# Will this change to a Trainium2 kernel pass its check?

The kernel runs 3 model parts in a row (bertb, ebf, cerebras) on the 8 cores of one Trainium2 chip. It is written with Tile and Bass and kept as a source tree under src/, which a build step joins into one file. The check builds it, runs it in the instruction-level simulator with the race detector on, and compares the outputs with a reference. The source before the change passes.

## The change

~~~diff
--- a/src/bertb/ffn.py
+++ b/src/bertb/ffn.py
@@ -1,7 +1,7 @@
 from src.bertb.config import LOC, WIDE
 from src.bertb.plan import B_DOWN, B_O
 from src.common import stream
-from src.common.mm import accumulate, pair
+from src.common.mm import accumulate, pair, warm
 from src.common.types import ACT
 from src.common.vec import column
 COLS = (slice(0, 64), slice(64, WIDE))
@@ -29,6 +29,7 @@
             accumulate(nc, ps, [(t["ones"][:, 0:m], t["rows0"][:, B_O + 384 * b : B_O + 384 * b + 384])], start=False, stop=False)
     for w in wo:
         stream.arrived(nc.tensor, s, w)
+    warm(k, 1, 12)
     nc.tensor.wait_ge(s.rx["mix0a"], 16)
     nc.tensor.wait_ge(s.rx["mix0b"], 16)
     nc.tensor.wait_ge(s.pool, n.pool)
--- a/src/bertb/norms.py
+++ b/src/bertb/norms.py
@@ -1,6 +1,6 @@
 from src.bertb.config import EPS
 from src.common import norm, transpose
-from src.common.mm import cols, halves, pair
+from src.common.mm import cols, halves, pair, warm
 from src.common.types import ALU
 from src.common.vec import column
 def stats0(k, n, ps, shift):
@@ -28,6 +28,7 @@
     stats0(k, n._replace(dve=n.dve + 4, pool=n.pool + 2), x0, True)
     nc.scalar.wait_ge(s.dve, n.dve + 8)
     norm.normalize(nc, s, t["zhat0"][:], x0, t["stat"], 128, 0)
+    warm(k, 1, 5)
     nc.tensor.wait_ge(s.dve, n.dve + 4)
     transpose.to_psum(nc, s, k.arena, t["zhat1"], t["ident"], 120, (4, 5))
     outs = [t["x1T"][:, c, 64:184] for c in range(6)]
@@ -35,6 +36,7 @@
     transpose.out_dve(nc, s, k.arena, outs, gain, bias, 120, 4)
     nc.scalar.wait_ge(s.pe, n.pe + 2)
     transpose.out_act(nc, s, k.arena, outs, gain, bias, 120, 5)
+    warm(k, 1, 7)
     nc.tensor.wait_ge(s.act, n.act + 1)
     for c in range(3):
         op = nc.tensor.transpose(k.arena.bank16(6 + c // 2, 128, 128, 128 * (c % 2)), t["zhat0"][:, 128 * c : 128 * c + 128], t["ident"][:])
--- a/src/cerebras/mlp.py
+++ b/src/cerebras/mlp.py
@@ -1,7 +1,7 @@
 from src.cerebras.config import COLS, EPS, T
 from src.cerebras.plan import B_DOWN
 from src.common import exchange, norm, stream
-from src.common.mm import accumulate, cols
+from src.common.mm import accumulate, cols, warm
 from src.common.types import ACT, ALU, F32
 from src.common.vec import column
 BANKS = (0, 5, 6, 7)
@@ -19,6 +19,7 @@
         nc.vector.wait_ge(s.pool, n.pool + 2 * i + 2)
         rows = t["xhat4"][:, i, :].rearrange("p (r c) -> p r c", r=8)
         nc.vector.tensor_scalar(rows, t["row_all"][:, :, i, 0:COLS], col(norm.MEAN), col(norm.RSTD), ALU.subtract, ALU.mult).then_inc(s.dve, 1)
+        warm(k, 1, (14, 6)[i])
         nc.tensor.wait_ge(s.dve, dve + 2)
         src = lambda c: k.arena.bank16(BANKS[2 * i + (c >= ON_DVE)], 128, 128, 128 * (c - ON_DVE if c >= ON_DVE else c))
         for c in range(12):
@@ -76,6 +77,7 @@
     nc.tensor.wait_ge(s.act, n.act)
     bias = (t["ones"][:, 0:128], t["rows2"][:, B_DOWN : B_DOWN + COLS])
     accumulate(nc, ps, [(t["ident"][:], t["row_own"][:, i, 0:COLS]), bias], stop=False)
+    warm(k, 2, (8, 4)[i])
     nc.tensor.wait_ge(s.rx["sum2" + "ab"[i]], 16)
     accumulate(nc, ps, [(t["ident"][:], t["sum_all"][:, r, i, :]) for r in range(8)], start=False).then_inc(s.pe, 1)
     nc.vector.wait_ge(s.pe, n.pe + 1)
--- a/src/cerebras/out.py
+++ b/src/cerebras/out.py
@@ -1,7 +1,7 @@
 from src.cerebras.config import COLS, head_a
 from src.cerebras.plan import B_O
 from src.common import exchange, stream
-from src.common.mm import accumulate
+from src.common.mm import accumulate, warm
 from src.common.types import F32
 def emit(k, n):
     nc, s, t = k.nc, k.s, k.t
@@ -11,6 +11,7 @@
     for i in range(2):
         accumulate(nc, bank(i), [(t["ident"][:], t["xs2"][:, i, :]), (t["ones"][:, 0:128], t["rows2"][:, B_O : B_O + COLS])], stop=False)
     stream.arrived(nc.tensor, s, w)
+    warm(k, 7, 8)
     for i in range(2):
         nc.tensor.wait_ge(s.rx["mix2a" if i == 0 else "mix2b"], 16)
         heads = [(t["mix_all"][:, 2 * j + i, 128:256], w.tensor[:, 3 * j + 1, :]) for j in range(4)]
--- a/src/cerebras/project.py
+++ b/src/cerebras/project.py
@@ -1,7 +1,7 @@
 from src.cerebras.config import SCALE, T
 from src.cerebras.plan import B_V
 from src.common import stream
-from src.common.mm import accumulate, cols
+from src.common.mm import accumulate, cols, warm
 from src.common.types import ACT, ALU
 from src.common.vec import column
 def gains(k, n):
@@ -25,6 +25,7 @@
         accumulate(nc, k.arena.bank(bank + a, 128, T), [(w.tensor[:, c, 128 * a : 128 * a + 128], t["hT"][:, c, :]) for c in range(12)]).then_inc(s.pe, 1)
 def emit(k, n):
     nc, s, t = k.nc, k.s, k.t
+    warm(k, 7, 14)
     nc.tensor.wait_ge(s.dve, n.dve)
     nc.tensor.wait_ge(s.act, n.act)
     bk, bq = cols(t["vec"], column("cerebras_b_k"), 2), cols(t["vec"], column("cerebras_b_q"), 2)
--- a/src/common/mm.py
+++ b/src/common/mm.py
@@ -4,6 +4,9 @@
         if after and i == 0:
             op.wait_op(after[0], after[1], "sem-ge")
     return op
+def warm(k, bank, n):
+    for _ in range(n):
+        k.nc.tensor.matmul(k.arena.bank(bank, 128, 512), k.t["ident"][:], k.t["ones"][:], start=True, stop=True)
 def pair(arena, bank, m):
     return arena.bank(bank, m, 1024).rearrange("p (b x) -> p b x", b=2)[:, :, 0:384]
 def halves(ap):
--- a/src/ebf/attend.py
+++ b/src/ebf/attend.py
@@ -65,10 +65,8 @@
     accumulate(nc, ps, [(t["probT"][:, h % 2, g, :], t["value_all"][:, g, HEAD * h : HEAD * h + HEAD]) for g in range(6)]).then_inc(att["av"], 1)
 def emit(k, n):
     nc, s, att, t = k.nc, k.s, k.s.att, k.t
-    nc.tensor.wait_ge(s.act, n.act)
-    nc.vector.memset(t["prob"][96:128], 0.0).then_inc(s.dve, 1)
-    nc.scalar.wait_ge(s.dve, n.dve + 1)
-    nc.tensor.wait_ge(s.dve, n.dve + 1)
+    nc.tensor.wait_ge(s.act, n.act - 5)
+    nc.scalar.wait_ge(s.pool, n.pool - 2)
     score(k, n, 0)
     score(k, n, 1)
     exponential(k, n, 0)
@@ -77,29 +75,32 @@
             exponential(k, n, h + 1)
         if h + 2 < HEADS:
             score(k, n, h + 2)
-        if h == 1:
-            conv.taps(k, n.pe, n.dve + 1, 0, 7)
+        if h == 0:
+            nc.tensor.wait_ge(s.dve, n.dve - 9)
+        elif h == 1:
+            nc.tensor.wait_ge(s.act, n.act)
+            conv.taps(k, n.pe, n.dve, 0, 7)
         elif h == 3:
-            conv.taps(k, n.pe + 2, n.dve + 2, 1, 7)
+            conv.taps(k, n.pe + 2, n.dve + 1, 1, 7)
         elif h == 5:
-            conv.taps(k, n.pe + 3, n.dve + 3, 2, 7)
+            conv.taps(k, n.pe + 3, n.dve + 2, 2, 7)
         elif h == 7:
-            conv.project(k, n.pe + 4, n.dve + 4, 0, 7)
+            conv.project(k, n.pe + 4, n.dve + 3, 0, 7)
         turn(k, n, h)
         copy(k, n, h)
         if h == 8:
-            nc.tensor.wait_ge(s.dve, n.dve + 7)
+            nc.tensor.wait_ge(s.dve, n.dve + 6)
         if h:
             product(k, n, h - 1)
     product(k, n, HEADS - 1)
     sums = t["max_sum"][:, 12:24]
     nc.vector.wait_ge(att["ex"], ATT["ex"] + HEADS)
     nc.vector.reciprocal(sums, sums).then_inc(s.dve, 1)
-    nc.vector.wait_ge(s.dve, n.dve + 8)
+    nc.vector.wait_ge(s.dve, n.dve + 7)
     nc.vector.wait_ge(att["av"], ATT["av"] + HEADS)
     mix = k.arena.bank(6, LOC, 768).rearrange("p (h e) -> p h e", h=HEADS)
     each = sums.unsqueeze(2).broadcast_to([LOC, HEADS, HEAD])
     nc.vector.tensor_tensor(t["mixn"][0:LOC, :].rearrange("p (h e) -> p h e", h=HEADS), mix, each, ALU.mult).then_inc(s.dve, 1)
-    conv.project(k, n.pe + 6, n.dve + 9, 1, 5)
-    return n._replace(pe=n.pe + 7, dve=n.dve + 12)
+    conv.project(k, n.pe + 6, n.dve + 8, 1, 5)
+    return n._replace(pe=n.pe + 7, dve=n.dve + 11)
 
--- a/src/ebf/gate.py
+++ b/src/ebf/gate.py
@@ -18,7 +18,7 @@
         if h % 6 == 0:
             stream.arrived(nc.tensor, s, w)
         if i < 4:
-            nc.tensor.wait_ge(s.dve, n.dve)
+            nc.tensor.wait_ge(s.dve, n.dve - 6)
             nc.tensor.wait_ge(s.act, n.act)
         ps, free = k.arena.bank(i % 4, 128, LOC), (s.act, n.act + i - 3) if i >= 4 else None
         weights = lambda c: w.tensor[:, c, 128 * (h % 6) : 128 * (h % 6) + 128]
@@ -29,6 +29,7 @@
     return n._replace(pe=n.pe + 26, act=n.act + 24, dve=n.dve + 5, pool=n.pool + 1)
 def sum_channels(k, n):
     k.nc.tensor.wait_ge(k.s.act, n.act + 12)
+    k.nc.tensor.wait_ge(k.s.dve, n.dve)
     ones = k.t["ones"][:, 0:128]
     accumulate(k.nc, k.arena.bank(4, 128, LOC), [(ones, k.t["uT"][:, c, :]) for c in range(12)]).then_inc(k.s.pe, 1)
 def everywhere(stat):
--- a/src/ebf/hand.py
+++ b/src/ebf/hand.py
@@ -1,5 +1,5 @@
 from src.common import exchange, norm
-from src.common.mm import halves
+from src.common.mm import halves, warm
 from src.ebf.config import EPS
 def emit(k, n):
     nc, s, t = k.nc, k.s, k.t
@@ -12,6 +12,7 @@
     nc.vector.wait_ge(s.act, n.act)
     norm.stats(nc, s, n.dve, n.pool, halves(x), t["stat"], m, 0, EPS, t["par"], shift=False)
     norm.apply(nc, s, n.dve + 3, n.pool + 2, t["xhat3"][:], x, t["stat"], m, 0)
+    warm(k, 1, 8)
     nc.tensor.wait_ge(s.dve, n.dve + 4)
     for c in range(6):
         op = nc.tensor.transpose(k.arena.bank16(0, 128, m, m * c), t["xhat3"][:, 128 * c : 128 * c + 128], t["ident"][0:m, 0:m])
--- a/src/ebf/mlp.py
+++ b/src/ebf/mlp.py
@@ -1,5 +1,5 @@
 from src.common import norm, stream, transpose
-from src.common.mm import accumulate, cols, halves, pair
+from src.common.mm import accumulate, cols, halves, pair, warm
 from src.common.types import ACT
 from src.common.vec import column
 from src.ebf.config import D, EPS, OWN
@@ -12,6 +12,7 @@
     norm.apply(nc, s, n.dve + 3, n.pool + 2, halves(t["xhat2"][:]), x, t["stat"], OWN, 0)
     nc.scalar.wait_ge(s.dve, n.dve + 4)
     nc.scalar.copy(halves(t["x2"][:]), x).then_inc(s.act, 1)
+    warm(k, 2, 8)
     nc.tensor.wait_ge(s.dve, n.dve + 4)
     transpose.to_psum(nc, s, k.arena, t["xhat2"], t["ident"], OWN, (0, 1))
     outs = [t["h2T"][:, c, :] for c in range(6)]
--- a/src/ebf/norm_in.py
+++ b/src/ebf/norm_in.py
@@ -1,5 +1,5 @@
 from src.common import norm, transpose
-from src.common.mm import cols, halves
+from src.common.mm import cols, halves, warm
 from src.common.vec import column
 from src.ebf.config import EPS, LOC
 def emit(k, n):
@@ -8,6 +8,7 @@
     nc.vector.wait_ge(s.dve, n.dve)
     norm.stats(nc, s, n.dve, n.pool, halves(x), t["stat"], LOC, 16, EPS, t["par"], shift=False)
     norm.apply(nc, s, n.dve + 3, n.pool + 2, t["xhat"][:], x, t["stat"], LOC, 16)
+    warm(k, 5, 16)
     nc.tensor.wait_ge(s.dve, n.dve + 4)
     transpose.to_psum(nc, s, k.arena, t["xhat"], t["ident"], LOC, (0, 1))
     nc.vector.wait_ge(s.pe, n.pe + 1)
--- a/src/ebf/taps.py
+++ b/src/ebf/taps.py
@@ -22,10 +22,12 @@
     k.nc.gpsimd.tensor_copy(k.t["sel"][:, 0:OWN].rearrange("p (g q) -> p g q", g=3), own(k.t["ident"][0:LOC, 0:LOC])).then_inc(k.s.pool, 1)
     return n._replace(pool=n.pool + 5)
 def late_pads(k, n):
+    k.nc.gpsimd.memset(k.t["prob"][96:128], 0.0).then_inc(k.s.pool, 1)
     k.nc.gpsimd.wait_ge(k.s.dve, n.dve)
+    k.nc.gpsimd.wait_ge(k.s.pool, n.pool + 1)
     for name in ("mT", "hid1T"):
         k.nc.gpsimd.memset(k.t[name][:, :, OWN:], 0.0).then_inc(k.s.pool, 1)
-    return n._replace(pool=n.pool + 2)
+    return n._replace(pool=n.pool + 3)
 def diagonals(k, out, first, taps):
     t, shape = k.t, [128, taps, 128]
     for c in range(12):
~~~

## Review

The diff adds warm, which writes a whole PSUM bank through nc.tensor.matmul and bumps no semaphore, reading ident and ones, and it calls warm on banks 1, 2, 5 and 7. Which lines of src/ place PSUM accesses by bank number, so that the live tenant of each warmed bank can be named?

~~~text
$ grep -rnE 'bank(16)?\(|pair\(|BANKS|to_psum\(|out_dve\(|out_act\(|"prob"|def emit\(' src
src/ebf/norm_in.py:5:def emit(k, n):
src/ebf/norm_in.py:12:    transpose.to_psum(nc, s, k.arena, t["xhat"], t["ident"], LOC, (0, 1))
src/ebf/norm_in.py:18:        transpose.out_dve(nc, s, k.arena, outs, gain, bias, LOC, 0)
src/ebf/norm_in.py:19:        transpose.out_act(nc, s, k.arena, outs, gain, bias, LOC, 1)
src/ebf/hand.py:4:def emit(k, n):
src/ebf/hand.py:17:        op = nc.tensor.transpose(k.arena.bank16(0, 128, m, m * c), t["xhat3"][:, 128 * c : 128 * c + 128], t["ident"][0:m, 0:m])
src/ebf/hand.py:20:    nc.vector.tensor_copy(t["hand_own"][:].rearrange("p c q -> p (c q)"), k.arena.bank16(0, 128, 6 * m)).then_inc(s.dve, 1)
src/ebf/mlp.py:9:    x = pair(k.arena, 4, OWN)
src/ebf/mlp.py:16:    transpose.to_psum(nc, s, k.arena, t["xhat2"], t["ident"], OWN, (0, 1))
src/ebf/mlp.py:20:    transpose.out_dve(nc, s, k.arena, outs, gain, bias, OWN, 0)
src/ebf/mlp.py:22:    transpose.out_act(nc, s, k.arena, outs, gain, bias, OWN, 1)
src/ebf/mlp.py:33:        ps, free = k.arena.bank(h % 4, 128, OWN), (s.act, n.act + h - 3) if h >= 4 else None
src/ebf/mlp.py:42:        ps = pair(k.arena, 6, 128)[:, b]
src/ebf/mlp.py:52:            op = accumulate(nc, pair(k.arena, 6, 128)[:, b], [(t["hid1T"][:, h, :], w.tensor[:, h % 6, 384 * b : 384 * b + 384])], start=False, stop=h == 11)
src/ebf/mlp.py:56:    nc.vector.tensor_copy(t["y1"][:, 0:384], pair(k.arena, 6, OWN)[:, 0]).then_inc(s.dve, 1)
src/ebf/mlp.py:58:    nc.scalar.copy(t["y1"][:, 384:], pair(k.arena, 6, OWN)[:, 1]).then_inc(s.act, 1)
src/ebf/project.py:16:        ps = k.arena.bank(2 + m % 2, 128, LOC)
src/ebf/project.py:35:        ps = pair(k.arena, 6, 128)[:, b]
src/ebf/project.py:40:    nc.vector.tensor_copy(t["value_own"][:, 0:384], pair(k.arena, 6, OWN)[:, 0]).then_inc(s.dve, 1)
src/ebf/project.py:42:    nc.scalar.copy(t["value_own"][:, 384:], pair(k.arena, 6, OWN)[:, 1]).then_inc(s.act, 1)
src/ebf/project.py:64:        ps, free = k.arena.bank(6 + m % 2, 128, LOC), (s.act, n.act + m - 1) if m >= 2 else None
src/ebf/merge.py:13:        op = nc.tensor.transpose(k.arena.bank16(c // 3, 128, LOC, LOC * (c % 3)), t["mixn"][0:LOC, 128 * c : 128 * c + 128], t["ident"][0:LOC, 0:LOC])
src/ebf/merge.py:18:    nc.vector.tensor_copy(flat(0), k.arena.bank16(0, 128, 3 * LOC)).then_inc(s.dve, 1)
src/ebf/merge.py:20:    nc.scalar.copy(flat(1), k.arena.bank16(1, 128, 3 * LOC)).then_inc(s.act, 1)
src/ebf/merge.py:26:        ps = k.arena.bank(2 + m % 4, 128, MID)
src/ebf/merge.py:41:def emit(k, n):
src/ebf/merge.py:46:        ps = pair(k.arena, 4, 128)[:, b]
src/ebf/merge.py:53:            op = accumulate(nc, k.arena.bank(g, 128, OWN, OWN * (c % 4)), [(t["dg3"][:, c, j, :], x[:, :, j : j + 32]) for j in range(3)])
src/ebf/merge.py:58:            nc.scalar.copy(out, k.arena.bank(g, 128, 4 * OWN).rearrange("p (c q) -> p c q", c=4)).then_inc(s.act, 1)
src/ebf/merge.py:61:            nc.vector.tensor_copy(out, k.arena.bank(g, 128, 4 * OWN).rearrange("p (c q) -> p c q", c=4)).then_inc(s.dve, 1)
src/ebf/merge.py:70:            op = accumulate(nc, pair(k.arena, 4, 128)[:, b], [(t["mT"][:, c, :], w[:, 384 * b : 384 * b + 384])], start=False, stop=c == 11)
src/ebf/gate.py:23:        ps, free = k.arena.bank(i % 4, 128, LOC), (s.act, n.act + i - 3) if i >= 4 else None
src/ebf/gate.py:33:    accumulate(k.nc, k.arena.bank(4, 128, LOC), [(ones, k.t["uT"][:, c, :]) for c in range(12)]).then_inc(k.s.pe, 1)
src/ebf/gate.py:39:    nc.vector.tensor_scalar(t["mean_g"][:], k.arena.bank(4, 128, LOC), 1.0 / CH, None, ALU.mult).then_inc(s.dve, 1)
src/ebf/gate.py:47:    var = k.arena.bank(5, LOC, 1)
src/ebf/gate.py:58:    accumulate(nc, k.arena.bank(4, 128, LOC), [(t["ones_f"][0:LOC, :], t["diag_g"][:])]).then_inc(s.pe, 1)
src/ebf/gate.py:60:    nc.vector.tensor_tensor(t["cT"][:], t["cT"][:], everywhere(k.arena.bank(4, 128, LOC)), ALU.mult).then_inc(s.dve, 1)
src/ebf/plan.py:42:            ("prob", [128, 2, D], BF16, 29344),
src/ebf/conv.py:11:        op = accumulate(nc, k.arena.bank(bank, 128, MID, MID * (c % 4)), [(t["dg7"][:, c, j, :], u[:, :, j : j + NEAR]) for j in range(TAPS)])
src/ebf/conv.py:16:    conv = k.arena.bank(bank, 128, 4 * MID).rearrange("p (c g q) -> p c g q", c=4, g=3)
(116 lines in all)
~~~

The list is capped at 40 of 116 lines, so the tenants of banks in bertb and cerebras remain unshown; it does show prob placed at offset 29344 on line 42 of src/ebf/plan.py. The diff moves the memset of prob to gpsimd in late_pads, earlier than before. Which tiles of src/ebf/plan.py share bytes with prob?

~~~text
$ cat -n src/ebf/plan.py | sed -n '1,80p'
1	from concourse import bass
2	from src.bertb import plan as before
3	from src.common import arena as A
4	from src.common.stream import Unit, by_chunks
5	from src.common.types import BF16, F32
6	from src.ebf.config import D, LOC, MID, OWN
7	PE_NORM = before.PE_END
8	PE_KEYS = PE_NORM + 2
9	PE_VALUES = PE_KEYS + 6
10	PE_GATE = PE_VALUES + 2
11	PE_QUERIES = PE_GATE + 26
12	PE_SCALE = PE_QUERIES + 6
13	PE_ATTEND = PE_SCALE + 1
14	PE_PROJECT = PE_ATTEND + 7
15	PE_MERGE = PE_PROJECT + 8
16	PE_NORM_M = PE_MERGE + 4
17	PE_UP = PE_NORM_M + 2
18	PE_DOWN = PE_UP + 12
19	PE_HAND = PE_DOWN + 1
20	PE_END = PE_HAND + 1
21	B_V, B_MERGE, B_DOWN = 0, 768, 1536
22	PB = 1552
23	def tensors(arena):
24	    diagonals = A.table(arena, A.DIAG, A.WORK, [("dg7", [128, 12, 7, 128], BF16, 0), ("dg3", [128, 12, 3, 128], BF16, 21504)])
25	    return diagonals | A.table(
26	        arena, A.WORK, A.END,
27	        [
28	            ("rows1", [128, 2304], BF16, 0),
29	            ("mixn", [128, D], BF16, 4608),
30	            ("mixT1", [128, 6, LOC], BF16, 6144),
31	            ("aT", [128, 12, LOC], BF16, 9632),
32	            ("uT", [128, 12, LOC], BF16, 12512),
33	            ("cT", [128, 12, LOC], BF16, 15392),
34	            ("sq", [128, 12, LOC], BF16, 18272),
35	            ("mean_g", [128, LOC], F32, 21152),
36	            ("var_g", [LOC, 2], F32, 21632),
37	            ("diag_g", [LOC, LOC], F32, 27840),
38	            ("gated", [128, 12, MID], BF16, 22112),
39	            ("pairT", [128, 12, MID], BF16, 24576),
40	            ("mT", [128, 12, 128], BF16, 15392),
41	            ("ones_f", [128, 128], F32, 27328),
42	            ("prob", [128, 2, D], BF16, 29344),
43	            ("probT", [128, 2, 6, 128], BF16, 32416),
44	            ("key_all", [128, 8, 6, OWN], BF16, 35648),
45	            ("value_all", [128, 6, D], BF16, 44864),
46	            ("xhat", [LOC, D], BF16, 54080),
47	            ("haT", [128, 6, LOC], BF16, 55616),
48	            ("hgT", [128, 6, LOC], BF16, 57056),
49	            ("key_own", [128, 6, OWN], BF16, 58496),
50	            ("value_own", [OWN, D], BF16, 59648),
51	            ("qT", [128, 6, 128], BF16, 61184),
52	            ("x2", [OWN, D], BF16, 65792),
53	            ("xhat2", [OWN, D], BF16, 67328),
54	            ("h2T", [128, 6, OWN], BF16, 68864),
55	            ("hid1T", [128, 12, 128], BF16, 18464),
56	            ("y1", [OWN, D], BF16, 61184),
57	            ("hand_all", [128, 8, 6, 32], BF16, 62720),
58	            ("max_sum", [LOC, 24], F32, 28320),
59	            ("sel", [LOC, 128], BF16, 27040),
60	            ("ha_own", [128, 6, 128], BF16, 68672),
61	            ("xhat3", [32, D], BF16, 54080),
62	            ("hand_own", [128, 6, 32], BF16, 58496),
63	        ],
64	    )
65	def units(ins, pbpad, pid):
66	    w = lambda name, c0, c1: ins[f"ebf_w_{name}"][:, c0:c1].rearrange("(k p) n -> p k n", p=128)
67	    rows = lambda name, r0, r1: ins[f"ebf_w_{name}"][r0:r1, :].rearrange("(k p) n -> p k n", p=128)
68	    out = [
69	        Unit("ebf_k", [128, 6, D], by_chunks(w("k", 0, D), 3), PE_VALUES),
70	        Unit("ebf_v", [128, 6, D], by_chunks(w("v", 0, D), 3), PE_GATE),
71	    ]
72	    for b, done in ((2, 6), (3, 12), (0, 19), (1, 26)):
73	        out.append(Unit(f"ebf_in{b}", [128, 6, D], by_chunks(w("in", D * b, D * b + D), 3), PE_GATE + done))
74	    out.append(Unit("ebf_q", [128, 6, D], by_chunks(w("q", 0, D), 3), PE_SCALE))
75	    for b in range(2):
76	        window = lambda q: bass.AP(pbpad, pid * -32 + (736 - 256 * (2 - q) + 6 * b * PB), [[1, 40], [PB, 6], [1, D]])
77	        parts = [(slice(40 * q, 40 * q + 40), window(q)) for q in range(3)]
78	        out.append(Unit(f"ebf_bias{b}", [LOC, 6, D], parts[0:2], PE_ATTEND + 2 + 4 * b, parts[2]))
79	    for b in range(2):
80	        out.append(Unit(f"ebf_out{b}", [128, 6, D], by_chunks(rows("out", D * b, D * b + D), 3), PE_PROJECT))
~~~

src/ebf/plan.py puts prob at A.WORK+29344 with 2*768*2 = 3072 bytes, ending at 32416, and line 42 overlaps no other row of that table. The bertb plan is imported as before and likely lays its own tiles in the same WORK region. Which bertb tiles cover 29344 to 32416, the bytes that the gpsimd memset writes?

~~~text
$ cat -n src/bertb/plan.py | sed -n '1,70p'
1	from concourse import bass
2	from src.bertb.config import D, HALF, LOC, T, WIDE
3	from src.common import arena as A
4	from src.common.stream import Unit, by_chunks
5	from src.common.types import BF16, F32
6	PAD = T + 8
7	def tensors(arena):
8	    first = [
9	        ("xs", [128, 10, D], BF16, 0),
10	        ("xT", [128, 6, PAD], BF16, 15360),
11	        ("wkqv", [128, 3, 6, 192], BF16, 30816),
12	        ("ka", [128, T], BF16, 42336),
13	        ("kb", [128, T], BF16, 44896),
14	        ("qa", [128, T], BF16, 47456),
15	        ("qbn", [64, PAD], BF16, 50016),
16	        ("qb", [128, 8 * HALF], BF16, 52608),
17	        ("vab", [128, 10, 2, 128], BF16, 54080),
18	        ("recv", [128, 8, WIDE], BF16, 59200),
19	        ("rows0", [128, 2112], BF16, 62272),
20	        ("own", [120, 2, D], BF16, 67136),
21	        ("gm_bm", [120, 2, D], BF16, 70208),
22	        ("pm", [128, 8], F32, 73280),
23	        ("nm", [128, 16], BF16, 73312),
24	        ("y0a", [128, 384], BF16, 73568),
25	        ("y0b", [120, D], BF16, 75104),
26	    ]
27	    over_xs = [
28	        ("pt", [128, 4, 512], BF16, 0),
29	        ("mixa", [64, PAD], BF16, 4096),
30	        ("send", [128, 8, LOC], BF16, 6688),
31	        ("rinv", [64, 512], F32, 9632),
32	        ("kept", [64, 2, 480], F32, 11680),
33	    ]
34	    ffn = [
35	        ("zhat0", [128, 384], BF16, 15360),
36	        ("zhat1", [120, D], BF16, 16896),
37	        ("x1T", [128, 6, WIDE], BF16, 18432),
38	        ("hidT", [128, 24, WIDE], BF16, 20736),
39	        ("tmp0", [128, 384], F32, 15360),
40	        ("gm_bm0", [128, 2, 384], BF16, 33024),
41	        ("tmp1", [120, D], F32, 29952),
42	    ]
43	    return A.table(arena, A.WORK, A.END, first + over_xs + ffn)
44	PE_PROJECT, PE_VEC, PE_ATTEND, PE_OUT, PE_NORM, PE_UP, PE_DOWN, PE_END = 0, 16, 19, 22, 24, 28, 52, 57
45	ATT = {"sc": 32, "mx": 32, "nm": 16, "rw": 16, "rc": 5, "st": 50, "ex": 50, "av": 50, "mv": 5}
46	B_KQV, B_O, B_DOWN = 0, 576, 1344
47	def units(ins):
48	    wo, up, down = ins["bertb_w_o"], ins["bertb_w_up"], ins["bertb_w_down"]
49	    lo, hi = slice(0, 64), slice(64, 128)
50	    out = []
51	    for h in range(2):
52	        a = bass.AP(wo, 128 * h * D, [[D, 64], [192 * D, 4], [1, D]])
53	        b = bass.AP(wo, 64 * D, [[D, 64], [192 * D, 4], [1, D]])
54	        out.append(Unit(f"bertb_wo{h}", [128, 4, D], [(lo, a), (hi, b)], PE_NORM))
55	    for b in range(4):
56	        src = up[:, 768 * b : 768 * b + 768].rearrange("(k p) n -> p k n", p=128)
57	        out.append(Unit(f"bertb_up{b}", [128, 6, 768], by_chunks(src, 3), PE_UP + 6 * b + 6))
58	    for b in range(4):
59	        src = down[768 * b : 768 * b + 768, :].rearrange("(k p) n -> p k n", p=128)
60	        out.append(Unit(f"bertb_down{b}", [128, 6, D], by_chunks(src, 3), PE_DOWN + b + 1 + b // 3))
61	    return out
~~~

src/bertb/plan.py places tmp1 at 29952, 768 fp32 values or 3072 bytes to 33024, on partitions 0 to 119, and hidT from 20736, so tmp1 shares 29952 to 32416 with prob on partitions 96 to 119. Which engines write and read tmp1 last in src/bertb/norms.py, and which semaphores do they raise?

~~~text
$ cat -n src/bertb/norms.py | sed -n '1,80p'
1	from src.bertb.config import EPS
2	from src.common import norm, transpose
3	from src.common.mm import cols, halves, pair
4	from src.common.types import ALU
5	from src.common.vec import column
6	def stats0(k, n, ps, shift):
7	    nc, s, stat = k.nc, k.s, k.t["stat"]
8	    nc.vector.bn_stats(out=stat[:, 0:6], in_=ps).then_inc(s.dve, 1)
9	    nc.vector.wait_ge(s.dve, n.dve + 1)
10	    nc.vector.tensor_copy(stat[0:64, 6:12], stat[64:128, 0:6]).then_inc(s.dve, 1)
11	    nc.vector.wait_ge(s.dve, n.dve + 2)
12	    two = stat[0:64, 0:12].rearrange("p (a b) -> p a b", a=2)
13	    nc.vector.bn_aggr(out=stat[0:64, norm.MEAN : norm.VAR + 1], in_=two).then_inc(s.dve, 1)
14	    norm.rstd(nc, s, n.dve + 3, n.pool, stat, 64, 0, EPS, k.t["par"])
15	    if shift:
16	        norm.shift_op(nc, s, n.pool + 2, stat, 64, 0)
17	    nc.vector.wait_ge(s.pool, n.pool + 2 + shift)
18	    last = norm.SHIFT if shift else norm.RSTD
19	    nc.vector.tensor_copy(stat[64:128, norm.MEAN : last + 1], stat[0:64, norm.MEAN : last + 1]).then_inc(s.dve, 1)
20	def norm_a(k, n):
21	    nc, s, t = k.nc, k.s, k.t
22	    gain, bias = cols(t["vec"], column("bertb_g_a"), 6), cols(t["vec"], column("bertb_b_a"), 6)
23	    x1, x0 = pair(k.arena, 2, 120), k.arena.bank(0, 128, 384)
24	    nc.vector.wait_ge(s.pe, n.pe - 1)
25	    norm.stats(nc, s, n.dve, n.pool, x1, t["stat"], 120, 16, EPS, t["par"], shift=False)
26	    norm.apply(nc, s, n.dve + 3, n.pool + 2, halves(t["zhat1"][:]), x1, t["stat"], 120, 16)
27	    nc.vector.wait_ge(s.pe, n.pe)
28	    stats0(k, n._replace(dve=n.dve + 4, pool=n.pool + 2), x0, True)
29	    nc.scalar.wait_ge(s.dve, n.dve + 8)
30	    norm.normalize(nc, s, t["zhat0"][:], x0, t["stat"], 128, 0)
31	    nc.tensor.wait_ge(s.dve, n.dve + 4)
32	    transpose.to_psum(nc, s, k.arena, t["zhat1"], t["ident"], 120, (4, 5))
33	    outs = [t["x1T"][:, c, 64:184] for c in range(6)]
34	    nc.vector.wait_ge(s.pe, n.pe + 1)
35	    transpose.out_dve(nc, s, k.arena, outs, gain, bias, 120, 4)
36	    nc.scalar.wait_ge(s.pe, n.pe + 2)
37	    transpose.out_act(nc, s, k.arena, outs, gain, bias, 120, 5)
38	    nc.tensor.wait_ge(s.act, n.act + 1)
39	    for c in range(3):
40	        op = nc.tensor.transpose(k.arena.bank16(6 + c // 2, 128, 128, 128 * (c % 2)), t["zhat0"][:, 128 * c : 128 * c + 128], t["ident"][:])
41	        if c:
42	            op.then_inc(s.pe, 1)
43	    for b in range(2):
44	        nc.vector.wait_ge(s.pe, n.pe + 3 + b)
45	        for c in ((0, 1), (2,))[b]:
46	            for half in range(2):
47	                src = k.arena.bank16(6 + b, 128, 64, 128 * (c % 2) + 64 * half)
48	                chunk = c + 3 * half
49	                nc.vector.tensor_scalar(t["x1T"][:, chunk, 0:64], src, gain[chunk], bias[chunk], ALU.mult, ALU.add).then_inc(s.dve, 1)
50	    return n._replace(dve=n.dve + 17, pool=n.pool + 5, act=n.act + 4, pe=n.pe + 4)
51	def norm_m1(k, n, pe):
52	    nc, s, t = k.nc, k.s, k.t
53	    ps = pair(k.arena, 6, 120)
54	    nc.vector.wait_ge(s.first["bcast"], 32)
55	    nc.vector.wait_ge(s.pe, pe)
56	    norm.stats(nc, s, n.dve, n.pool, ps, t["stat"], 120, 16, EPS, t["par"], shift=False)
57	    nc.vector.wait_ge(s.dve, n.dve + 3)
58	    scale(k, n._replace(dve=n.dve + 3, pool=n.pool + 2), halves(t["tmp1"][:]), ps, halves(t["gm_bm"][:, 0, :]), t["stat"][0:120, 16:32])
59	    nc.vector.scalar_tensor_tensor(
60	        t["y0b"][:], t["tmp1"][:], t["stat"][0:120, 16 + norm.RSTD : 17 + norm.RSTD], t["gm_bm"][:, 1, :], ALU.mult, ALU.add
61	    ).then_inc(s.dve, 1)
62	    return n._replace(dve=n.dve + 5, pool=n.pool + 2)
63	def norm_m0(k, n, pe):
64	    nc, s, t = k.nc, k.s, k.t
65	    ps = k.arena.bank(4, 128, 384)
66	    nc.vector.wait_ge(s.first["bcast0"], 64)
67	    nc.vector.wait_ge(s.pe, pe)
68	    stats0(k, n, ps, False)
69	    nc.vector.wait_ge(s.dve, n.dve + 4)
70	    scale(k, n._replace(dve=n.dve + 4, pool=n.pool + 2), t["tmp0"][:], ps, t["gm_bm0"][:, 0, :], t["stat"][:, 0:16])
71	    rstd = t["stat"][:, norm.RSTD : norm.RSTD + 1]
72	    nc.vector.scalar_tensor_tensor(t["y0a"][:], t["tmp0"][:], rstd, t["gm_bm0"][:, 1, :], ALU.mult, ALU.add).then_inc(s.dve, 1)
73	    return n._replace(dve=n.dve + 6, pool=n.pool + 2)
74	def scale(k, n, tmp, ps, gain, stat):
75	    nc, s = k.nc, k.s
76	    nc.vector.scalar_tensor_tensor(tmp, ps, stat[:, norm.MEAN : norm.MEAN + 1], gain, ALU.subtract, ALU.mult).then_inc(s.dve, 1)
77	    nc.vector.wait_ge(s.dve, n.dve + 1)
78	    nc.vector.wait_ge(s.pool, n.pool)
~~~

The diff shows late_pads(k, n) with a gpsimd memset that now comes ahead of its dve wait. Where in src/ is late_pads called, and which calls surround it?

~~~text
$ grep -rnE 'late_pads|taps\.|n = |attend\.emit|gate\.|norm_in\.|hand\.emit|norms\.|ebf import|bertb import' src
src/ebf/mlp.py:54:    n = n._replace(pe=n.pe + 12, act=n.act + 12)
src/ebf/plan.py:2:from src.bertb import plan as before
src/ebf/taps.py:24:def late_pads(k, n):
src/ebf/attend.py:5:from src.ebf import conv
src/schedule.py:2:from src.bertb import attend, ffn, load, norms, output, project
src/schedule.py:3:from src.bertb import plan as bertb_plan
src/schedule.py:15:from src.ebf import attend as ebf_attend
src/schedule.py:16:from src.ebf import gate, hand, merge, mlp, norm_in, taps
src/schedule.py:17:from src.ebf import load as ebf_load
src/schedule.py:18:from src.ebf import output as ebf_output
src/schedule.py:19:from src.ebf import plan as ebf_plan
src/schedule.py:20:from src.ebf import project as ebf_project
src/schedule.py:35:            n = bertb(k, pid)
src/schedule.py:36:            n = ebf(k, n, pid)
src/schedule.py:41:    n = Counts()
src/schedule.py:45:    n = consts.emit(nc, s, n, t)
src/schedule.py:53:    n = project.frames(k, n)
src/schedule.py:54:    n = project.emit(k, n)
src/schedule.py:55:    n = project.half_of_b(k, n)
src/schedule.py:56:    n = vec.transpose(nc, s, n, k.arena, t["vec_rows"], t["ident"], t["vec"], 0)
src/schedule.py:57:    n = taps.gate(k, n)
src/schedule.py:58:    n = attend.emit(k, n)
src/schedule.py:59:    n = attend.send_a(k, n)
src/schedule.py:61:    n = ffn.pads(k, n)
src/schedule.py:64:    n = taps.merge(k, n)
src/schedule.py:65:    n = ffn.project(k, n)
src/schedule.py:67:    n = norms.norm_a(k, n)
src/schedule.py:70:    n = ffn.down(k, before_up)
src/schedule.py:71:    n = norms.norm_m1(k, n, bertb_plan.PE_END - 1)
src/schedule.py:72:    return taps.select(k, n)
src/schedule.py:74:    n = norm_in.emit(k, n)
src/schedule.py:75:    n = ebf_project.keys(k, n)
src/schedule.py:76:    n = ebf_project.values(k, n)
src/schedule.py:78:    n = norms.norm_m0(k, n, bertb_plan.PE_END)
src/schedule.py:80:    n = gate.up(k, n)
src/schedule.py:81:    n = ebf_project.queries(k, n)
src/schedule.py:82:    n = gate.scale(k, n)
src/schedule.py:83:    n = taps.late_pads(k, n)
src/schedule.py:84:    n = ebf_attend.emit(k, n)
src/schedule.py:85:    n = cer_load.zero(k, n)
(62 lines in all)
~~~

Those lines show tmp1 last read by vector in norm_m1 (line 60), called at line 71 of src/schedule.py, long before late_pads at line 83; tmp0 is written and read by vector in norm_m0 at line 78, just before gate.up, worth 6 dve. tmp0 covers 15360 to 16896, overlapping uT and cT. The diff cuts the gate.up wait by 6: which engine writes uT and cT in src/ebf/gate.py, and behind what?

~~~text
$ cat -n src/ebf/gate.py | sed -n '1,66p'
1	from src.common import stream
2	from src.common.mm import accumulate, cols
3	from src.common.types import ACT, ALU
4	from src.common.vec import column
5	from src.ebf.config import CH, EPS, LOC
6	ORDER = tuple(range(12, 24)) + tuple(range(12))
7	SUM_AT, VAR_AT = 13, 20
8	def up(k, n):
9	    nc, s, t = k.nc, k.s, k.t
10	    bias = cols(t["vec"], column("ebf_b_in"), 24)
11	    for i, h in enumerate(ORDER):
12	        if i == SUM_AT:
13	            sum_channels(k, n)
14	            center(k, n)
15	        if i == VAR_AT:
16	            variance(k, n)
17	        w = k.u[f"ebf_in{h // 6}"]
18	        if h % 6 == 0:
19	            stream.arrived(nc.tensor, s, w)
20	        if i < 4:
21	            nc.tensor.wait_ge(s.dve, n.dve)
22	            nc.tensor.wait_ge(s.act, n.act)
23	        ps, free = k.arena.bank(i % 4, 128, LOC), (s.act, n.act + i - 3) if i >= 4 else None
24	        weights = lambda c: w.tensor[:, c, 128 * (h % 6) : 128 * (h % 6) + 128]
25	        accumulate(nc, ps, [(weights(c), t["hgT"][:, c, :]) for c in range(6)], after=free).then_inc(s.pe, 1)
26	        nc.scalar.wait_ge(s.pe, n.pe + i + 1 + (i >= SUM_AT) + (i >= VAR_AT))
27	        dst = t["uT"][:, h - 12, :] if h >= 12 else t["aT"][:, h, :]
28	        nc.scalar.activation(out=dst, in_=ps, func=ACT.Gelu_apprx_tanh, bias=bias[h]).then_inc(s.act, 1)
29	    return n._replace(pe=n.pe + 26, act=n.act + 24, dve=n.dve + 5, pool=n.pool + 1)
30	def sum_channels(k, n):
31	    k.nc.tensor.wait_ge(k.s.act, n.act + 12)
32	    ones = k.t["ones"][:, 0:128]
33	    accumulate(k.nc, k.arena.bank(4, 128, LOC), [(ones, k.t["uT"][:, c, :]) for c in range(12)]).then_inc(k.s.pe, 1)
34	def everywhere(stat):
35	    return stat.unsqueeze(1).broadcast_to([128, 12, LOC])
36	def center(k, n):
37	    nc, s, t = k.nc, k.s, k.t
38	    nc.vector.wait_ge(s.pe, n.pe + SUM_AT + 1)
39	    nc.vector.tensor_scalar(t["mean_g"][:], k.arena.bank(4, 128, LOC), 1.0 / CH, None, ALU.mult).then_inc(s.dve, 1)
40	    nc.vector.wait_ge(s.dve, n.dve + 1)
41	    nc.vector.tensor_tensor(t["cT"][:], t["uT"][:], everywhere(t["mean_g"][:]), ALU.subtract).then_inc(s.dve, 1)
42	    nc.vector.wait_ge(s.dve, n.dve + 2)
43	    nc.vector.tensor_tensor(t["sq"][:], t["cT"][:], t["cT"][:], ALU.mult).then_inc(s.dve, 1)
44	def variance(k, n):
45	    nc, s, t = k.nc, k.s, k.t
46	    nc.tensor.wait_ge(s.dve, n.dve + 3)
47	    var = k.arena.bank(5, LOC, 1)
48	    accumulate(nc, var, [(t["sq"][:, c, :], t["ones"][:, 0:1]) for c in range(12)]).then_inc(s.pe, 1)
49	    nc.vector.wait_ge(s.pe, n.pe + VAR_AT + 2)
50	    nc.vector.tensor_scalar(t["var_g"][:, 0:1], var, 1.0 / CH, EPS, ALU.mult, ALU.add).then_inc(s.dve, 1)
51	    nc.gpsimd.wait_ge(s.dve, n.dve + 4)
52	    nc.gpsimd.tensor_tensor(t["var_g"][:, 1:2], t["var_g"][:, 0:1], t["par"][0:LOC, 4:5], ALU.pow).then_inc(s.pool, 1)
53	    nc.vector.wait_ge(s.pool, n.pool + 1)
54	    nc.vector.tensor_scalar(t["diag_g"][:], t["ident"][0:LOC, 0:LOC], t["var_g"][:, 1:2], None, ALU.mult).then_inc(s.dve, 1)
55	def scale(k, n):
56	    nc, s, t = k.nc, k.s, k.t
57	    nc.tensor.wait_ge(s.dve, n.dve)
58	    accumulate(nc, k.arena.bank(4, 128, LOC), [(t["ones_f"][0:LOC, :], t["diag_g"][:])]).then_inc(s.pe, 1)
59	    nc.vector.wait_ge(s.pe, n.pe + 1)
60	    nc.vector.tensor_tensor(t["cT"][:], t["cT"][:], everywhere(k.arena.bank(4, 128, LOC)), ALU.mult).then_inc(s.dve, 1)
61	    gain, bias = cols(t["vec"], column("ebf_g_s"), 12), cols(t["vec"], column("ebf_b_s"), 12)
62	    nc.vector.wait_ge(s.dve, n.dve + 1)
63	    nc.scalar.wait_ge(s.dve, n.dve + 1)
64	    for c in range(7):
65	        nc.vector.tensor_scalar(t["uT"][:, c, :], t["cT"][:, c, :], gain[c], bias[c], ALU.mult, ALU.add).then_inc(s.dve, 1)
66	    for c in range(7, 12):
~~~

gate.py line 28 shows scalar writing uT chunk h-12 at step i = h-12; uT is 12512 to 15392, so chunk 11 reaches 32 bytes into tmp0 at 15360. The full dve wait now sits in sum_channels, step 13, after the step 11 write. Does src/schedule.py place anything between norm_m0 and gate.up, such as line 79, that still orders scalar or tensor behind vector?

~~~text
$ cat -n src/schedule.py | sed -n '22,100p'
22	    nc = tc.nc
23	    with ExitStack() as stack:
24	        arena = A.Arena(nc, stack)
25	        t = consts.tensors(arena) | bertb_plan.tensors(arena) | ebf_plan.tensors(arena) | cer_plan.tensors(arena)
26	        shapes = {"y0": [1280, 768], "y1": [768, 768], "y1_all": [256, 768], "xpad": [264, 768], "pbpad": [12, ebf_plan.PB]}
27	        dram = {name: nc.dram_tensor(f"{name}_rows", shape, BF16) for name, shape in shapes.items()}
28	        pid = nc.sync.partition_id()
29	        units = stream.place(arena, bertb_plan.units(ins) + ebf_plan.units(ins, dram["pbpad"], pid) + cer_plan.units(ins, pid))
30	        k = Kernel(nc, sems.alloc(tc), t, units, arena, ins, dram)
31	        done = {(k.s.done, 1): [dram["y0"][:]], (k.s.done, 2): [dram["y1"][:]], (k.s.done, 3): [t["y2_all0"][:]]}
32	        rest = [x[:] for name, x in t.items() if name != "y2_all0"] + [u.tensor[:] for u in units.values()]
33	        done[k.s.done, 4] = rest + [arena.psum[:]] + [dram[x][:] for x in ("y1_all", "xpad", "pbpad")]
34	        with tc.tile_critical(name="stack", done=done):
35	            n = bertb(k, pid)
36	            n = ebf(k, n, pid)
37	            cerebras(k, n, pid)
38	        store(tc, outs, dram, t)
39	def bertb(k, pid):
40	    nc, s, t = k.nc, k.s, k.t
41	    n = Counts()
42	    consts.load_id(nc, s, t)
43	    load.first_act(k)
44	    load.first_sync(k)
45	    n = consts.emit(nc, s, n, t)
46	    load.first_pool(k)
47	    load.rows_sync(k)
48	    load.own_sync(k, pid)
49	    vec.load(nc, s, k.ins, t["vec_rows"])
50	    cer_load.columns(k, pid)
51	    ebf_load.position_bias(k)
52	    stream.load(nc, s, [u for u in k.u.values() if u.after <= bertb_plan.PE_OUT])
53	    n = project.frames(k, n)
54	    n = project.emit(k, n)
55	    n = project.half_of_b(k, n)
56	    n = vec.transpose(nc, s, n, k.arena, t["vec_rows"], t["ident"], t["vec"], 0)
57	    n = taps.gate(k, n)
58	    n = attend.emit(k, n)
59	    n = attend.send_a(k, n)
60	    attend.send_b(k)
61	    n = ffn.pads(k, n)
62	    load.late_sync(k)
63	    ebf_load.rows(k, n.pool)
64	    n = taps.merge(k, n)
65	    n = ffn.project(k, n)
66	    stream.load(nc, s, [u for u in k.u.values() if bertb_plan.PE_OUT < u.after <= ebf_plan.PE_ATTEND])
67	    n = norms.norm_a(k, n)
68	    before_up = n
69	    ffn.up(k, n)
70	    n = ffn.down(k, before_up)
71	    n = norms.norm_m1(k, n, bertb_plan.PE_END - 1)
72	    return taps.select(k, n)
73	def ebf(k, n, pid):
74	    n = norm_in.emit(k, n)
75	    n = ebf_project.keys(k, n)
76	    n = ebf_project.values(k, n)
77	    ebf_project.send(k, n)
78	    n = norms.norm_m0(k, n, bertb_plan.PE_END)
79	    output.send(k, n)
80	    n = gate.up(k, n)
81	    n = ebf_project.queries(k, n)
82	    n = gate.scale(k, n)
83	    n = taps.late_pads(k, n)
84	    n = ebf_attend.emit(k, n)
85	    n = cer_load.zero(k, n)
86	    cer_load.rows(k, n, pid)
87	    stream.load(k.nc, k.s, [u for u in k.u.values() if u.after > ebf_plan.PE_ATTEND])
88	    n = merge.project(k, n)
89	    n = merge.emit(k, n)
90	    n = mlp.norm_m(k, n)
91	    before_up = n
92	    mlp.up(k, n)
93	    n = mlp.down(k, before_up)
94	    n = hand.emit(k, n)
95	    ebf_output.send(k, n)
96	    exchange.collect(k, "out0", output.SENDS)
97	    return n
98	def cerebras(k, n, pid):
99	    n = cer_load.masks(k, n)
100	    cer_load.residual(k, pid)
~~~

src/schedule.py puts output.send of bertb on line 79 between norm_m0 (78) and gate.up (80). That is where scalar could still be made to wait for vector's last tmp0 read before it writes uT chunk 11. On which engines does src/bertb/output.py wait for dve?

~~~text
$ cat -n src/bertb/output.py | sed -n '1,40p'
1	from src.common import exchange
2	SENDS = 5
3	def send(k, n):
4	    k.nc.gpsimd.wait_ge(k.s.dve, n.dve)
5	    y0a, y0b, out = k.t["y0a"], k.t["y0b"], k.dram["y0"]
6	    for rank, to_rank0 in exchange.arms(k):
7	        for b in range(2):
8	            to_rank0(out[64 * rank : 64 * rank + 64, 384 * b : 384 * b + 384], y0a[64 * b : 64 * b + 64, :], "out0")
9	        for g in range(3):
10	            row = 512 + 256 * g + 32 * rank
11	            to_rank0(out[row : row + 32, :], y0b[40 * g + 4 : 40 * g + 36, :], "out0")
~~~

The same schedule shows late_pads (83) before attention (84), and at the head of emit in src/ebf/attend.py the diff lowers tensor's act wait to n.act - 5 and replaces scalar's dve wait by a pool wait for n.pool - 2, while tensor's dve wait moves into the loop at h == 0 as n.dve - 9. Which counts do score, exponential, turn, copy and product in that file wait on, and does any of them still include the removed vector memset?

~~~text
$ cat -n src/ebf/attend.py | sed -n '1,70p'
1	from src.bertb.plan import ATT
2	from src.common import stream
3	from src.common.mm import accumulate
4	from src.common.types import ACT, ALU, AX
5	from src.ebf import conv
6	from src.ebf.config import HEAD, HEADS, LOC
7	def rows_of(tensor, head):
8	    return tensor[64 * (head % 2) : 64 * (head % 2) + 64]
9	def score(k, n, h):
10	    nc, s, att, t = k.nc, k.s, k.s.att, k.t
11	    bias = k.u[f"ebf_bias{h // 6}"]
12	    if h % 6 == 0:
13	        stream.arrived(nc.tensor, s, bias)
14	    free = (att["ex"], ATT["ex"] + h - 1) if h >= 2 else None
15	    ps = k.arena.bank(2 * (h % 2), 128, 768)
16	    for g in range(3):
17	        window = bias.tensor[:, h % 6, 256 * g : 256 * g + 256].rearrange("p (r a i) -> p a r i", r=8, a=2)
18	        op = accumulate(nc, ps[:, 256 * g : 256 * g + 256], [(t["flip"][0:LOC, :], window)], start=g != 1, stop=False, after=None if g else free)
19	    if h % 6 == 5:
20	        op.then_inc(s.pe, 1)
21	    if h in (0, 6):
22	        nc.tensor.wait_ge(s.rx[f"key{h // 6}"], 16)
23	    for g in range(3):
24	        keys = rows_of(t["key_all"], h)[:, :, h // 2, 32 * g : 32 * g + 32].rearrange("p r (a i) -> p a r i", a=2)
25	        op = accumulate(nc, ps[:, 256 * g : 256 * g + 256], [(rows_of(t["qT"], h)[:, h // 2, :], keys)], start=False, stop=g != 0)
26	    op.then_inc(att["sc"], 1)
27	    nc.vector.wait_ge(att["sc"], ATT["sc"] + h + 1)
28	    nc.vector.tensor_reduce(t["max_sum"][:, h : h + 1], ps[0:LOC], AX.X, ALU.max, negate=True).then_inc(att["nm"], 1)
29	def exponential(k, n, h):
30	    nc, att, t = k.nc, k.s.att, k.t
31	    nc.scalar.wait_ge(att["nm"], ATT["nm"] + h + 1)
32	    if h >= 2:
33	        nc.scalar.wait_ge(att["st"], ATT["st"] + h - 1)
34	    nc.scalar.activation(
35	        out=t["prob"][0:LOC, h % 2, :], in_=k.arena.bank(2 * (h % 2), LOC, 768), func=ACT.Exp, bias=t["max_sum"][:, h : h + 1],
36	        accum_out=t["max_sum"][:, 12 + h : 13 + h],
37	    ).then_inc(att["ex"], 1)
38	def turn(k, n, h):
39	    nc, att, t = k.nc, k.s.att, k.t
40	    copied = "rc" if h % 2 else "mx"
41	    nc.tensor.wait_ge(att["ex"], ATT["ex"] + h + 1)
42	    if h >= 2:
43	        nc.tensor.wait_ge(att[copied], ATT[copied] + h // 2)
44	    for g in range(6):
45	        op = nc.tensor.transpose(k.arena.bank16(4 + h % 2, 128, 128, 128 * g), t["prob"][:, h % 2, 128 * g : 128 * g + 128], t["ident"][:])
46	    op.then_inc(att["st"], 1)
47	def copy(k, n, h):
48	    engine = k.nc.scalar if h % 2 else k.nc.vector
49	    att, t = k.s.att, k.t
50	    engine.wait_ge(att["st"], ATT["st"] + h + 1)
51	    if h >= 2:
52	        engine.wait_ge(att["av"], ATT["av"] + h - 1)
53	    dst, src = t["probT"][:, h % 2].rearrange("p g q -> p (g q)"), k.arena.bank16(4 + h % 2, 128, 768)
54	    if h % 2:
55	        k.nc.scalar.copy(dst, src).then_inc(att["rc"], 1)
56	    else:
57	        k.nc.vector.tensor_copy(dst, src).then_inc(att["mx"], 1)
58	def product(k, n, h):
59	    nc, s, att, t = k.nc, k.s, k.s.att, k.t
60	    if h in (0, 6):
61	        nc.tensor.wait_ge(s.rx[f"val{h // 6}"], 16)
62	    copied = "rc" if h % 2 else "mx"
63	    nc.tensor.wait_ge(att[copied], ATT[copied] + h // 2 + 1)
64	    ps = k.arena.bank(6, 128, HEAD, HEAD * h)
65	    accumulate(nc, ps, [(t["probT"][:, h % 2, g, :], t["value_all"][:, g, HEAD * h : HEAD * h + HEAD]) for g in range(6)]).then_inc(att["av"], 1)
66	def emit(k, n):
67	    nc, s, att, t = k.nc, k.s, k.s.att, k.t
68	    nc.tensor.wait_ge(s.act, n.act)
69	    nc.vector.memset(t["prob"][96:128], 0.0).then_inc(s.dve, 1)
70	    nc.scalar.wait_ge(s.dve, n.dve + 1)
~~~

src/bertb/output.py line 4 makes gpsimd alone in that file wait for norm_m0's dve count, so it gives tensor and scalar no order. In gate.up, tensor waits through stream.arrived for ebf_in2 and ebf_in3 at steps 0 and 6. Which engine starts the stream loads in src/common/stream.py, and what must it wait for?

~~~text
$ grep -rnE . src/common/stream.py
1:from typing import NamedTuple
2:from src.common.arena import BASE, N_SLOT, SLOT
3:from src.common.sems import N_LOAD
4:from src.common.types import BF16
5:class Unit(NamedTuple):
6:    name: str
7:    shape: list
8:    halves: list
9:    done: int
10:    third: tuple = ()
11:def by_chunks(source, k):
12:    rows = slice(None)
13:    return [((rows, slice(0, k)), source[:, 0:k]), ((rows, slice(k, None)), source[:, k:])]
14:class Placed(NamedTuple):
15:    name: str
16:    tensor: object
17:    number: int
18:    halves: list
19:    after: int
20:    third: tuple
21:def place(arena, units):
22:    out = {}
23:    for u, unit in enumerate(units):
24:        assert len(unit.halves) == 2, unit.name
25:        t = arena.place(unit.name, unit.shape, BF16, BASE + u % N_SLOT * SLOT)
26:        out[unit.name] = Placed(unit.name, t, u, unit.halves, units[u - N_SLOT].done if u >= N_SLOT else 0, unit.third)
27:    return out
28:def load(nc, s, units):
29:    for p in units:
30:        if p.after:
31:            nc.sync.wait_ge(s.pe, p.after)
32:        if p.number >= N_LOAD:
33:            nc.sync.wait_ge(s.load[p.number % N_LOAD], 32 * (p.number // N_LOAD))
34:        for index, source in p.halves:
35:            nc.sync.dma_start(out=p.tensor[index], in_=source).then_inc(s.load[p.number % N_LOAD], 16)
36:        if p.third:
37:            nc.sync.dma_start(out=p.tensor[p.third[0]], in_=p.third[1]).then_inc(s.first[p.name], 16)
38:def arrived(engine, s, p):
39:    engine.wait_ge(s.load[p.number % N_LOAD], 32 * (p.number // N_LOAD + 1))
40:    if p.third:
(41 lines in all)
~~~

src/common/stream.py lines 28 to 37 show sync starting the loads behind pe counts and earlier load counts, without a dve wait, so arrival of ebf_in3 gives no order after norm_m0. The overlap of uT chunk 11 and tmp0 rests on LOC and on how A.table uses base and offset. What do the definitions of LOC, WORK and table in src/ say?

~~~text
$ grep -rnE '^LOC|LOC[ ,a-zA-Z_]*=|^WORK|WORK[ ,A-Z_]*=|def table|return \{.*place|def place|alloc.*(base|offset|addr)' src
src/ebf/config.py:5:LOC = 3 * WIN
src/common/arena.py:9:WORK = DIAG + DIAG_BYTES
src/common/arena.py:18:    def place(self, name, shape, dtype, offset):
src/common/arena.py:20:        return self.nc.alloc_sbuf_tensor_at(name, shape, dtype, offset=offset)
src/common/arena.py:25:def table(arena, base, limit, rows):
src/common/stream.py:21:def place(arena, units):
src/build.py:181:    def place(name):
src/bertb/config.py:11:LOC = 64 + SEGS * WIN
~~~

LOC is 3*WIN in src/ebf/config.py, and both tables pass A.WORK to table in src/common/arena.py, but WIN and the address formula were not shown. Is WIN 40, does table add base and offset, and which lines of src/ make scalar wait for dve, since such a wait after norm_m0 would order the uT write?

~~~text
$ grep -rnE '^WIN\b|base \+|scalar\.wait_ge\((k\.)?s\.dve' src
src/ebf/config.py:4:WIN = 40
src/ebf/mlp.py:13:    nc.scalar.wait_ge(s.dve, n.dve + 4)
src/ebf/gate.py:63:    nc.scalar.wait_ge(s.dve, n.dve + 1)
src/ebf/attend.py:70:    nc.scalar.wait_ge(s.dve, n.dve + 1)
src/common/norm.py:5:    st = stat[0:m, base : base + 12].rearrange("p (a b) -> p a b", a=2)
src/common/norm.py:9:    nc.vector.bn_aggr(out=stat[0:m, base + MEAN : base + VAR + 1], in_=st).then_inc(s.dve, 1)
src/common/norm.py:14:    col = lambda c: stat[0:m, base + c : base + c + 1]
src/common/norm.py:20:    col = lambda c: stat[0:m, base + c : base + c + 1]
src/common/norm.py:24:    col = lambda c: stat[0:m, base + c : base + c + 1]
src/common/norm.py:29:    col = lambda c: stat[0:m, base + c : base + c + 1]
src/common/arena.py:31:        assert base + offset + size <= limit, (name, base + offset + size, limit)
src/common/arena.py:32:        out[name] = arena.place(name, shape, dtype, base + offset)
src/cerebras/mlp.py:15:        col = lambda c: stat[:, base + c : base + c + 1]
src/cerebras/mlp.py:17:        nc.vector.bn_aggr(out=stat[:, base + norm.MEAN : base + norm.VAR + 1], in_=t["row_all"][:, :, i, COLS:].bitcast(F32)).then_inc(s.dve, 1)
src/cerebras/attend.py:17:        nc.scalar.wait_ge(s.dve, n.dve + u + 1)
src/cerebras/out.py:21:        nc.scalar.wait_ge(s.dve, n.dve + i + 1)
src/bertb/config.py:8:WIN = OWN + 2 * HALO
src/bertb/norms.py:29:    nc.scalar.wait_ge(s.dve, n.dve + 8)
~~~

WIN is 40, so LOC is 120; table adds base and offset (src/common/arena.py line 32). Of the scalar waits on s.dve by that spelling, src/bertb/norms.py line 29 precedes norm_m0 and src/ebf/gate.py line 63 follows gate.up. Nothing read orders scalar's uT chunk 11 write after vector's tmp0 accesses. Does the check report that pair of accesses?

## Verdict

1. The change lowers the tensor wait in gate.up to n.dve - 6 and puts the full wait in sum_channels. norm_m0, called before it with only output.send between, makes exactly those 6 dve increments (4 in stats0, 1 in scale, 1 at norms.py line 72).
2. tmp0 starts at WORK+15360. uT starts at WORK+12512 and has 12*120*2 = 2880 bytes, so it ends at 15392. Chunk 11 shares 32 bytes with tmp0.
3. Before, tensor waited for norm_m0, and scalar waited for tensor (gate.py line 26), so the uT write followed the last tmp0 read.
4. Now scalar writes chunk 11 at step 11, while sum_channels comes at step 13. Bank reuse waits on act, stream loads wait on pe and load, and output.send makes gpsimd wait for dve. None orders scalar behind vector: vector may still write or read tmp0. This risk weighs most and comes out as a data race.
5. The early prob memset overlaps hidT and tmp1. It is closed: gpsimd waited at output.py line 4 for dve after norm_m1 and norm_m0, and norm_m0 waited for PE_END.
6. prob in attention: scalar waits for n.pool - 2, the count of the first memset in late_pads, and turn waits for ex, which follows it.
7. Open: tenants of the warmed banks in bertb and cerebras, the act - 5 and dve - 9 counts in attention, and later pool waits. They were not read and weigh less.

Forecast: data race.

## The check

~~~text
tile_stack_bertb_ebf_cerebras.py: 42 modules, 1976 lines
E   concourse.bass_interp.WorkerRaceCondition: Worker process crashed during simulation: 1 (exit code 1), 2 (exit code 1), 3 (exit code 1), 4 (exit code 1), 5 (exit code 1), 6 (exit code 1), 7 (exit code 1), 8 (exit code 1)
E   Worker 1 raised bass_rust.RaceCondition: Single-core race (core 0)
E   WRITE(timed_kernel/uT_139) without proper synchronization with prior op READ(timed_kernel/tmp0_130) which is DVE instruction #138, but this WRITE is only synchronized with DVE instructions through #132.
E   Prior Instruction I-1904 : DVE TensorScalarPtr wait:S[pool]>=60 out=[dt.bfloat16@timed_kernel/y0a_119_set:[[384, 128], [1, 384]]] in=[dt.float32@timed_kernel/tmp0_130_set:[[384, 128], [1, 384]], dt.float32@timed_kernel/stat_103_set+14:[[32, 128], [1, 1]], dt.bfloat16@timed_kernel/gm_bm0_131_set+384:[[768, 128], [1, 384]]] op0=AluOpType.mult reverse0=False op1=AluOpType.add reverse1=False apply_transpose=False is_tensor_scalar_addr=False is_scalar_tensor_tensor=True is_tensor_tensor_scan=False negate_second_output=False  update:S[dve]++1 layer=timed_kernel
E   Current Instruction I-2781 : ACT Activation wait:S[pe]>=79 out=[dt.bfloat16@timed_kernel/uT_139_set+1320:[[1440, 128], [1, 120]]] in=[dt.float32@psum_set+1536:[[4096, 128], [1, 120]], dt.float32@timed_kernel/vec_97_set+83:[[384, 128], [1, 1]], 1, 0] func=ActivationFunctionType.Gelu_apprx_tanh  update:S[act]++1 layer=timed_kernel
E   Prior READ AP: PhysicalAccessPattern(ap=[[384, 128], [1, 384]], offset=0, dtype=dt.float32, dynamic_ap_info=None, memref='timed_kernel/tmp0_130', memsetref='timed_kernel/tmp0_130_set', shape_register=None, bass_ap=None)
E   Current WRITE AP: PhysicalAccessPattern(ap=[[1440, 128], [1, 120]], offset=1320, dtype=dt.bfloat16, dynamic_ap_info=None, memref='timed_kernel/uT_139', memsetref='timed_kernel/uT_139_set', shape_register=None, bass_ap=None)
E   Shadow view of prior READ:1245
E   Shadow view of current WRITE:1300
E   Prior Instruction Traceback:
E     File "test_sim_stack_bertb_ebf_cerebras.py", line 1161, in test_tile_stack_bertb_ebf_cerebras
E       _rtest()
E     File "test_sim_stack_bertb_ebf_cerebras.py", line 867, in test_tile_stack_bertb_ebf_cerebras
E       _ret = tile_stack_bertb_ebf_cerebras_kernel(tc, ins, outs)
E     File "src/main.py:15, in tile_stack_bertb_ebf_cerebras_kernel
E       schedule__run(tc, ins, outs)
E     File "src/schedule.py:36, in schedule__run
E       n = schedule__ebf(k, n, pid)
E     File "src/schedule.py:78, in schedule__ebf
E       n = bertb_norms__norm_m0(k, n, bertb_plan__PE_END)
E     File "src/bertb/norms.py:74, in bertb_norms__norm_m0
E       nc.vector.scalar_tensor_tensor(t["y0a"][:], t["tmp0"][:], rstd, t["gm_bm0"][:, 1, :], common_types__ALU.mult, common_types__ALU.add).then_inc(s.dve, 1)
E   Current Instruction Traceback:
E     File "test_sim_stack_bertb_ebf_cerebras.py", line 1161, in test_tile_stack_bertb_ebf_cerebras
E       _rtest()
E     File "test_sim_stack_bertb_ebf_cerebras.py", line 867, in test_tile_stack_bertb_ebf_cerebras
E       _ret = tile_stack_bertb_ebf_cerebras_kernel(tc, ins, outs)
E     File "src/main.py:15, in tile_stack_bertb_ebf_cerebras_kernel
E       schedule__run(tc, ins, outs)
E     File "src/schedule.py:36, in schedule__run
E       n = schedule__ebf(k, n, pid)
E     File "src/schedule.py:80, in schedule__ebf
E       n = ebf_gate__up(k, n)
E     File "src/ebf/gate.py:28, in ebf_gate__up
E       nc.scalar.activation(out=dst, in_=ps, func=common_types__ACT.Gelu_apprx_tanh, bias=bias[h]).then_inc(s.act, 1)
E   caused by RuntimeError: in instruction I-2781: OpDebugInfo(OpDebugInfoData { op_name: None, tensorizer_id: None, filename: Some("tile_stack_bertb_ebf_cerebras.py"), lineno: Some(1483), bass_funcname: Some("ebf_gate__up"), kernel_name: Some("test_tile_stack_bertb_ebf_cerebras:timed_kernel"), 
E   (The other workers' errors are in this exception's `raised`, and on stderr.)
1 failed
~~~

## Finding the cause

The check reports a race: scalar's uT write at src/ebf/gate.py line 28 is ordered only through DVE instruction 132, while the tmp0 read is instruction 138, six later. A wait at step 11 is the candidate repair. The attention counts n.act - 5 and n.dve - 9 stayed open: how many act and dve increments does scale make at the end of src/ebf/gate.py?

~~~text
$ cat -n src/ebf/gate.py | sed -n '8,80p'
8	def up(k, n):
9	    nc, s, t = k.nc, k.s, k.t
10	    bias = cols(t["vec"], column("ebf_b_in"), 24)
11	    for i, h in enumerate(ORDER):
12	        if i == SUM_AT:
13	            sum_channels(k, n)
14	            center(k, n)
15	        if i == VAR_AT:
16	            variance(k, n)
17	        w = k.u[f"ebf_in{h // 6}"]
18	        if h % 6 == 0:
19	            stream.arrived(nc.tensor, s, w)
20	        if i < 4:
21	            nc.tensor.wait_ge(s.dve, n.dve - 6)
22	            nc.tensor.wait_ge(s.act, n.act)
23	        ps, free = k.arena.bank(i % 4, 128, LOC), (s.act, n.act + i - 3) if i >= 4 else None
24	        weights = lambda c: w.tensor[:, c, 128 * (h % 6) : 128 * (h % 6) + 128]
25	        accumulate(nc, ps, [(weights(c), t["hgT"][:, c, :]) for c in range(6)], after=free).then_inc(s.pe, 1)
26	        nc.scalar.wait_ge(s.pe, n.pe + i + 1 + (i >= SUM_AT) + (i >= VAR_AT))
27	        dst = t["uT"][:, h - 12, :] if h >= 12 else t["aT"][:, h, :]
28	        nc.scalar.activation(out=dst, in_=ps, func=ACT.Gelu_apprx_tanh, bias=bias[h]).then_inc(s.act, 1)
29	    return n._replace(pe=n.pe + 26, act=n.act + 24, dve=n.dve + 5, pool=n.pool + 1)
30	def sum_channels(k, n):
31	    k.nc.tensor.wait_ge(k.s.act, n.act + 12)
32	    k.nc.tensor.wait_ge(k.s.dve, n.dve)
33	    ones = k.t["ones"][:, 0:128]
34	    accumulate(k.nc, k.arena.bank(4, 128, LOC), [(ones, k.t["uT"][:, c, :]) for c in range(12)]).then_inc(k.s.pe, 1)
35	def everywhere(stat):
36	    return stat.unsqueeze(1).broadcast_to([128, 12, LOC])
37	def center(k, n):
38	    nc, s, t = k.nc, k.s, k.t
39	    nc.vector.wait_ge(s.pe, n.pe + SUM_AT + 1)
40	    nc.vector.tensor_scalar(t["mean_g"][:], k.arena.bank(4, 128, LOC), 1.0 / CH, None, ALU.mult).then_inc(s.dve, 1)
41	    nc.vector.wait_ge(s.dve, n.dve + 1)
42	    nc.vector.tensor_tensor(t["cT"][:], t["uT"][:], everywhere(t["mean_g"][:]), ALU.subtract).then_inc(s.dve, 1)
43	    nc.vector.wait_ge(s.dve, n.dve + 2)
44	    nc.vector.tensor_tensor(t["sq"][:], t["cT"][:], t["cT"][:], ALU.mult).then_inc(s.dve, 1)
45	def variance(k, n):
46	    nc, s, t = k.nc, k.s, k.t
47	    nc.tensor.wait_ge(s.dve, n.dve + 3)
48	    var = k.arena.bank(5, LOC, 1)
49	    accumulate(nc, var, [(t["sq"][:, c, :], t["ones"][:, 0:1]) for c in range(12)]).then_inc(s.pe, 1)
50	    nc.vector.wait_ge(s.pe, n.pe + VAR_AT + 2)
51	    nc.vector.tensor_scalar(t["var_g"][:, 0:1], var, 1.0 / CH, EPS, ALU.mult, ALU.add).then_inc(s.dve, 1)
52	    nc.gpsimd.wait_ge(s.dve, n.dve + 4)
53	    nc.gpsimd.tensor_tensor(t["var_g"][:, 1:2], t["var_g"][:, 0:1], t["par"][0:LOC, 4:5], ALU.pow).then_inc(s.pool, 1)
54	    nc.vector.wait_ge(s.pool, n.pool + 1)
55	    nc.vector.tensor_scalar(t["diag_g"][:], t["ident"][0:LOC, 0:LOC], t["var_g"][:, 1:2], None, ALU.mult).then_inc(s.dve, 1)
56	def scale(k, n):
57	    nc, s, t = k.nc, k.s, k.t
58	    nc.tensor.wait_ge(s.dve, n.dve)
59	    accumulate(nc, k.arena.bank(4, 128, LOC), [(t["ones_f"][0:LOC, :], t["diag_g"][:])]).then_inc(s.pe, 1)
60	    nc.vector.wait_ge(s.pe, n.pe + 1)
61	    nc.vector.tensor_tensor(t["cT"][:], t["cT"][:], everywhere(k.arena.bank(4, 128, LOC)), ALU.mult).then_inc(s.dve, 1)
62	    gain, bias = cols(t["vec"], column("ebf_g_s"), 12), cols(t["vec"], column("ebf_b_s"), 12)
63	    nc.vector.wait_ge(s.dve, n.dve + 1)
64	    nc.scalar.wait_ge(s.dve, n.dve + 1)
65	    for c in range(7):
66	        nc.vector.tensor_scalar(t["uT"][:, c, :], t["cT"][:, c, :], gain[c], bias[c], ALU.mult, ALU.add).then_inc(s.dve, 1)
67	    for c in range(7, 12):
68	        nc.scalar.activation(out=t["uT"][:, c, :], in_=t["cT"][:, c, :], func=ACT.Identity, bias=bias[c], scale=gain[c]).then_inc(s.act, 1)
69	    nc.vector.wait_ge(s.dve, n.dve + 8)
70	    nc.vector.wait_ge(s.act, n.act + 5)
71	    for side, edge in ((2, slice(0, 4)), (3, slice(LOC - 4, LOC))):
72	        nc.vector.tensor_scalar(t["uT"][:, :, edge], t["uT"][:, :, edge], t["par"][:, side : side + 1], None, ALU.mult).then_inc(s.dve, 1)
73	    return n._replace(pe=n.pe + 1, dve=n.dve + 10, act=n.act + 5)
~~~

scale makes 10 dve and 5 act increments, so in attention n.dve - 9 counts the cT product that reads bank 4 and n.act - 5 counts all before scale's five activations. The repair has scalar wait for n.dve at step 11 alone, the step that writes uT chunk 11. Does the check pass with it?

The race detector names the write of uT by scalar at src/ebf/gate.py line 28 against the read of tmp0 by vector in norm_m0 at src/bertb/norms.py line 74. The write has bf16 offset 1320, which is 11*120, so it is chunk 11, bytes 15152 to 15392 of WORK; tmp0 begins at 15360, and 32 bytes are shared. norm_m0 makes 6 dve increments. The detector sees order through DVE instruction 132 and the read is 138, 6 later. The changed line 21 of src/ebf/gate.py waits for n.dve - 6, and the full wait moved to sum_channels is at step 13, after the write of step 11. Before the change tensor waited for n.dve at step 0, and scalar followed tensor.

~~~diff
--- a/src/ebf/gate.py
+++ b/src/ebf/gate.py
@@ -24,6 +24,8 @@
         weights = lambda c: w.tensor[:, c, 128 * (h % 6) : 128 * (h % 6) + 128]
         accumulate(nc, ps, [(weights(c), t["hgT"][:, c, :]) for c in range(6)], after=free).then_inc(s.pe, 1)
         nc.scalar.wait_ge(s.pe, n.pe + i + 1 + (i >= SUM_AT) + (i >= VAR_AT))
+        if h == 23:
+            nc.scalar.wait_ge(s.dve, n.dve)
         dst = t["uT"][:, h - 12, :] if h >= 12 else t["aT"][:, h, :]
         nc.scalar.activation(out=dst, in_=ps, func=ACT.Gelu_apprx_tanh, bias=bias[h]).then_inc(s.act, 1)
     return n._replace(pe=n.pe + 26, act=n.act + 24, dve=n.dve + 5, pool=n.pool + 1)
~~~

The race between uT and tmp0 should be gone, because scalar waits for all six increments of norm_m0 before it writes chunk 11, and norm_m0 waits for nothing in gate.up. The check likely passes; the tenants of the warmed banks in bertb and cerebras remain unread.

~~~text
tile_stack_bertb_ebf_cerebras.py: 42 modules, 1978 lines
E   concourse.bass_interp.WorkerRaceCondition: Worker process crashed during simulation: 1 (exit code 1), 2 (exit code 1), 3 (exit code 1), 4 (exit code 1), 5 (exit code 1), 6 (exit code 1), 7 (exit code 1), 8 (exit code 1)
E   Worker 1 raised bass_rust.RaceCondition: Serialization hazard (Pool instruction with Q7 core 6 writing SBUF partitions 96-111 then Pool instruction with Q7 core 0 writing SBUF partitions 96-111): the earlier instruction is Pool instruction #70 and engine Pool is only synchronized with Pool instructions through #69 when the current instruction issues; two Q7 cores both reading, or both writing, the same 16 SBUF partitions at the same time can corrupt data and hang the Pool engine (seen on trn2 hardware). Make the Pool engine wait for the earlier instruction's completion before it issues the current one.
E   Earlier instruction:
E   I-2885 :  PL TensorTensor wait:S[dve]>=86 out=[dt.float32@timed_kernel/var_g_143_set+1:[[2, 120], [1, 1]]] in=[dt.float32@timed_kernel/var_g_143_set:[[2, 120], [1, 1]], dt.float32@timed_kernel/par_99_set+4:[[8, 120], [1, 1]]] op=AluOpType.pow  update:S[pool]++1 layer=timed_kernel
E   Current instruction:
E   I-2991 :  PL Memset out=[dt.bfloat16@timed_kernel/prob_149_set+147456:[[1536, 32], [1, 1536]]] mode=Const constant=0  update:S[pool]++1 layer=timed_kernel
E   (The other workers' errors are in this exception's `raised`, and on stderr.)
1 failed
~~~

The uT and tmp0 race is no longer reported. The detector now stops on core 0 at the prob memset in late_pads: Pool instruction 70, the pow of variance in src/ebf/gate.py, is not awaited by gpsimd before the memset issues. Does a wait for n.pool ahead of the memset cure that?

The message names the pow on var_g (Pool instruction 70, 120 partitions, Q7 core 6 on partitions 96 to 111) and then the memset of prob on 32 partitions from 96, where Q7 core 0 writes the same 16 partitions. Pool is synchronized with Pool instructions through 69 only. The pow is issued by variance in src/ebf/gate.py and is the one pool increment that up returns; vector waits for it, but gpsimd does not before the memset issues. The changed line in late_pads of src/ebf/taps.py puts the memset in front of the gpsimd wait for n.dve, and the diag_g product, which waits for the pow, is counted in that dve value. The wait for n.pool + 1 comes after the memset. A wait for n.pool before it awaits the pow.

~~~diff
--- a/src/ebf/taps.py
+++ b/src/ebf/taps.py
@@ -22,6 +22,7 @@
     k.nc.gpsimd.tensor_copy(k.t["sel"][:, 0:OWN].rearrange("p (g q) -> p g q", g=3), own(k.t["ident"][0:LOC, 0:LOC])).then_inc(k.s.pool, 1)
     return n._replace(pool=n.pool + 5)
 def late_pads(k, n):
+    k.nc.gpsimd.wait_ge(k.s.pool, n.pool)
     k.nc.gpsimd.memset(k.t["prob"][96:128], 0.0).then_inc(k.s.pool, 1)
     k.nc.gpsimd.wait_ge(k.s.dve, n.dve)
     k.nc.gpsimd.wait_ge(k.s.pool, n.pool + 1)
~~~

The memset now issues after the pow has completed, so the serialization hazard at prob should be gone, and the memset still precedes the wait for n.dve. The check likely passes; what later phases do with the warmed banks has not been read.

~~~text
tile_stack_bertb_ebf_cerebras.py: 42 modules, 1979 lines
Relative error of output 0 in the simulator: 3.541e-03
Relative error of output 1 in the simulator: 5.658e-03
Relative error of output 2 in the simulator: 6.332e-03
1 passed
~~~

The fix was run again with one part left out at a time (lines of the changed kernel):
- src/ebf/gate.py:27: needed; without it: E   concourse.bass_interp.WorkerRaceCondition: Worker process crashed during simulation: 1 (exit code 1), 2 (exit code 1), 3 (exit code 1), 4 (exit code 1), 5 (exit code 1), 6 (exit code 1), 7 (exit c
- src/ebf/taps.py:25: needed; without it: E   concourse.bass_interp.WorkerRaceCondition: Worker process crashed during simulation: 1 (exit code 1), 2 (exit code 1), 3 (exit code 1), 4 (exit code 1), 5 (exit code 1), 6 (exit code 1), 7 (exit c

## Why

In src/ebf/gate.py the change lowered tensor's early wait to n.dve - 6 and put the wait for n.dve at step 13. Scalar writes uT chunk 11, sharing 32 bytes with tmp0, at step 11, not ordered after vector's tmp0 read in norm_m0. The first check named that pair; with a scalar wait for n.dve at step 11 it was no longer reported.

The verdict was right, but the first try failed: steps 5 and 6 weighed the prob memset's overlaps and later use, not variance's pow, which gpsimd did not await before issuing the memset, a Pool serialization hazard. With a wait for n.pool before it the check passed.

The chunk 11 write raced with norm_m0's six increments awaited by tensor only after it, and held with them awaited before it, by tensor originally and by scalar finally.

Read before the verdict: src/ebf/plan.py:1-80, src/bertb/plan.py:1-70, src/bertb/norms.py:1-80, src/ebf/gate.py:1-66, src/schedule.py:22-100, src/bertb/output.py:1-40, src/ebf/attend.py:1-70.
